# Will this change to a Trainium2 kernel pass its check?

The kernel runs 3 model parts in a row (lintf, moonenc, read2) on the 8 cores of one Trainium2 chip. It is written with Tile and Bass and kept as a source tree under src/, which a build step joins into one file. The check builds it, runs it in the instruction-level simulator with the race detector on, and compares the outputs with a reference. The source before the change passes.

## The change

~~~diff
--- a/src/common/arena.py
+++ b/src/common/arena.py
@@ -3,11 +3,11 @@
 SIZE = {BF: 2, F32: 4}
 REGIONS = {
     "const": (0, 6400),
-    "mail": (6400, 2048),
-    "moon": (8448, 63232),
-    "table": (71680, 55296),
-    "flip": (126976, 55296),
-    "live": (182272, 30560),
+    "mail": (6400, 3136),
+    "moon": (9536, 63232),
+    "table": (72768, 55296),
+    "flip": (128064, 55296),
+    "live": (183360, 29472),
 }
 TOTAL = 212832
 BANKS = 8
--- a/src/common/norms.py
+++ b/src/common/norms.py
@@ -32,14 +32,17 @@
     nc.vector.scalar_tensor_tensor(
         t.shift[:rows, n:n + 1], t.mv[:rows, n, 0:1], -1.0, t.root[:rows, n:n + 1], op0=Alu.mult, op1=Alu.mult
     ).then_inc(k.shift, 1)
-def scale(k, n, h, x, rows, pool=False):
+def scale(k, n, h, x, rows, engine):
     nc, t = k.nc, k.norm
     root, minus = t.root[:rows, n:n + 1], t.shift[:rows, n:n + 1]
-    (nc.gpsimd if pool else nc.scalar).wait_ge(k.shift, n + 1)
-    if pool:
-        nc.gpsimd.tensor_scalar(h, x, root, minus, op0=Alu.mult, op1=Alu.add).then_inc(k.scaled, 1)
+    if engine is nc.vector:
+        engine.drain()
     else:
-        nc.scalar.activation(h, x, Act.Identity, bias=minus, scale=root).then_inc(k.scaled, 1)
+        engine.wait_ge(k.shift, n + 1)
+    if engine is nc.scalar:
+        engine.activation(h, x, Act.Identity, bias=minus, scale=root).then_inc(k.scaled, 1)
+    else:
+        engine.tensor_scalar(h, x, root, minus, op0=Alu.mult, op1=Alu.add).then_inc(k.scaled, 1)
 def finish(k, done, count, *tensors):
     t = k.norm
     done[(k.stat, count)] = [t.st, t.mv, t.root, t.power, *tensors]
--- a/src/common/warm.py
+++ b/src/common/warm.py
@@ -1,9 +1,9 @@
 from src.common.core import whole
-def inline(k, bank, count):
+def inline(k, bank, count, blocks=4):
     ident = k.const.ident
-    wide = ident[:].rearrange("p (o n) -> p o n", o=1).to_broadcast([128, 4, 128])
+    wide = ident[:].rearrange("p (o n) -> p o n", o=1).to_broadcast([128, blocks, 128])
     for _ in range(count):
-        put = k.nc.tensor.matmul(k.banks[bank][:].rearrange("p (o n) -> p o n", o=4), ident[:], wide, start=True, stop=True)
+        put = k.nc.tensor.matmul(k.banks[bank][:, :128 * blocks].rearrange("p (o n) -> p o n", o=blocks), ident[:], wide, start=True, stop=True)
     return put
 def run(k, bank, count):
     done = {}
--- a/src/lintf/finish.py
+++ b/src/lintf/finish.py
@@ -16,8 +16,8 @@
     with k.tc.tile_critical(name="lintf_finish", done=done):
         half(k, t, 0, done)
         k.nc.tensor.nop().then_inc(k.pace, 1)
-        k.nc.vector.drain()
-        k.nc.vector.tensor_copy(x[:], t.y0[0][:, :416]).then_inc(k.e0, 1)
+        k.nc.scalar.wait_ge(k.mm_d, 1)
+        k.nc.scalar.copy(x[:], t.y0[0][:, :416]).then_inc(k.e0, 1)
         done[(k.e0, 1)] = [t.y0[0], x]
         whole(done)
 def second(k, t):
--- a/src/lintf/norm1.py
+++ b/src/lintf/norm1.py
@@ -7,7 +7,7 @@
         norms.shift(k, i - 1, 128)
         if i >= 4:
             k.nc.gpsimd.wait_ge(k.flip, i - 3)
-        norms.scale(k, i - 1, t.h[:, (i - 1) % 3, :], t.x[i - 1][:], 128, pool=True)
+        norms.scale(k, i - 1, t.h[:, (i - 1) % 3, :], t.x[i - 1][:], 128, k.nc.gpsimd)
 def flip(k, t, i):
     k.nc.tensor.wait_ge(k.scaled, i + 1)
     if i >= 4:
--- a/src/lintf/outproj.py
+++ b/src/lintf/outproj.py
@@ -21,7 +21,7 @@
     nc, n = k.nc, k.norm
     norms.gather(k, 0, 2, OWN, EPS)
     norms.shift(k, 0, OWN)
-    norms.scale(k, 0, t.h2[:, :512], t.res[:, :512], OWN)
+    norms.scale(k, 0, t.h2[:, :512], t.res[:, :512], OWN, nc.scalar)
     nc.vector.drain()
     nc.vector.tensor_scalar(t.h2[:, 512:], t.res[:, 512:], n.root[:OWN, 0:1], n.shift[:OWN, 0:1],
                             op0=Alu.mult, op1=Alu.add).then_inc(k.e0, 1)
--- a/src/lintf/plan.py
+++ b/src/lintf/plan.py
@@ -24,10 +24,10 @@
         ("mix", "live", 13856, (128, 6, 128), BF),
         ("mixT", "mail", 0, (128, 8, 6, 16), BF),
         ("mixA", "live", 16928, (128, 8, 96), BF),
-        ("res", "live", 24640, (96, 1024), F32),
+        ("res", "live", 24448, (96, 1024), F32),
         *((f"h2T{c}", "mail", 768 * c, (128, 4, 96), BF) for c in range(2)),
-        ("xr", "live", 18496, (96, 1024), BF),
-        ("h2", "live", 20544, (96, 1024), BF),
+        ("xr", "live", 18304, (96, 1024), BF),
+        ("h2", "live", 20352, (96, 1024), BF),
         *((f"y0_{c}", "flip", 16384 + 1024 * c, (96, 512), BF) for c in range(2)),
     ])
     t.x = [getattr(t, f"x{i}") for i in range(6)]
--- a/src/moonenc/enter.py
+++ b/src/moonenc/enter.py
@@ -50,10 +50,10 @@
     k.nc.gpsimd.memset(t.hd_q[:, :, HEAD:AUG], 0.0).then_inc(k.e0, 1)
     k.nc.gpsimd.wait_ge(k.mm, 3)
     k.nc.gpsimd.memset(t.qM[:], 0.0).then_inc(k.e1, 1)
-def run(k, t, l):
+def run(k, t, l, rows):
     nc, done, c, b = k.nc, {}, k.const, k.banks
     with k.tc.tile_critical(name=f"moon_enter{l}", done=done):
-        norm.run(k, t, "moonenc_g_a", l, 0, 0, 0)
+        norm.run(k, t, rows[:, :WIDTH], "moonenc_g_a", l, 0, 0, 0, 14)
         clear(k, t)
         norm.ready(k, 0, 0)
         for n in range(3):
@@ -68,7 +68,7 @@
         rest(k, t, 1)
         flip(k, t, 1)
         keep_queries(k, t)
-        norms.finish(k, done, 1, t.x)
+        norms.finish(k, done, 1, rows)
         done[(k.flip, 4)] = [t.h, t.hd_k, t.hd_q, c.ident, b[3], b[4], b[5], b[6], b[7]]
         done[(k.flip_a, 1)] = [b[7]]
         done[(k.flip_a, 2)] = [t.kT, b[3]]
--- a/src/moonenc/layer.py
+++ b/src/moonenc/layer.py
@@ -2,9 +2,9 @@
 from src.common.core import BF
 from src.moonenc import enter
 from src.moonenc import attend as second
-def enter_and_share(k, t, l):
+def enter_and_share(k, t, l, rows):
     with exchange.open_(k, 3, t.kA, t.vA) as cc:
-        enter.run(k, t, l)
+        enter.run(k, t, l, rows)
         keys = exchange.gather(cc, 0, t.kA[:], t.kT[:], "R p k t -> S p R k t")
         values = 0
         for i in range(6):
--- a/src/moonenc/mlp.py
+++ b/src/moonenc/mlp.py
@@ -17,7 +17,7 @@
                            Act.Gelu_apprx_tanh).then_inc(k.mm_a, 1)
 def run(k, t, l):
     nc = k.nc
-    norm.run(k, t, "moonenc_g_m", l, 6, 5, 1)
+    norm.run(k, t, t.x[:], "moonenc_g_m", l, 6, 5, 1, 9)
     norm.ready(k, 5, 1)
     nc.scalar.preload_act_table(Act.Gelu_apprx_tanh)
     for g in range(3):
--- a/src/moonenc/norm.py
+++ b/src/moonenc/norm.py
@@ -1,14 +1,13 @@
 from src.common import constants, flips, norms, warm
 from src.moonenc.config import EPS, KP, KT, OWN
-WARM = 9
 BANKS = (7, 5)
-def run(k, t, gain, l, flipped, left_a, left_d):
+def run(k, t, x, gain, l, flipped, left_a, left_d, idle):
     nc = k.nc
     gains = constants.column(k, gain, 4 * l)
-    norms.stats(k, 0, t.x[:], OWN, EPS)
+    norms.stats(k, 0, x, OWN, EPS)
     norms.shift(k, 0, OWN)
-    norms.scale(k, 0, t.h[:], t.x[:], OWN)
-    warm.inline(k, 6, WARM)
+    norms.scale(k, 0, t.h[:], x, OWN, nc.vector)
+    warm.inline(k, 6, idle)
     nc.tensor.wait_ge(k.scaled, 1)
     for g in range(2):
         nc.tensor.wait_ge((k.flip_a, k.flip_d)[g], (left_a, left_d)[g])
--- a/src/moonenc/plan.py
+++ b/src/moonenc/plan.py
@@ -21,15 +21,15 @@
         ("inv", "live", 13344, (96, 8), F32),
         ("qT", "live", 13376, (128, 8, 96), BF),
         ("h", "live", 14912, (96, 416), BF),
-        ("hT", "live", 16064, (128, 4, 96), BF),
+        ("hT", "live", 15872, (128, 4, 96), BF),
         ("qM", "live", 14912, (128, 8, 96), BF),
-        ("x", "live", 16832, (96, 416), F32),
-        ("turn", "live", 18496, (96, 4, 8, 16, 2), F32),
-        ("kB", "live", 18496, (128, 4, 6, 128), BF),
-        ("gT", "live", 18496, (128, 13, 96), BF),
-        ("pT", "live", 24640, (128, 8, 3, 96), BF),
-        ("tab", "live", 29248, (96, 2, 16, 2), F32),
-        ("raw", "live", 29504, (96, 2, 16), BF),
+        ("x", "live", 16640, (96, 416), F32),
+        ("turn", "live", 18304, (96, 4, 8, 16, 2), F32),
+        ("kB", "live", 18304, (128, 4, 6, 128), BF),
+        ("gT", "live", 18304, (128, 13, 96), BF),
+        ("pT", "live", 24448, (128, 8, 3, 96), BF),
+        ("tab", "live", 29056, (96, 2, 16, 2), F32),
+        ("raw", "live", 29312, (96, 2, 16), BF),
         ("mix", "live", 0, (96, 416), BF),
         ("mT", "live", 832, (KP, 4, 96), BF),
         ("y1", "live", 14912, (96, 416), BF),
--- a/src/moonenc/scores.py
+++ b/src/moonenc/scores.py
@@ -1,10 +1,12 @@
-from src.common import flips
+from src.common import flips, warm
 from src.common.core import Alu, AX
 from src.moonenc.config import HEAD, OWN, PAD
 def multiply(k, t, n):
     p, u, half = n // 4, n % 2, n // 2 % 2
     if n >= 3:
         k.nc.tensor.wait_ge(k.score_d, n - 2)
+    if n % 2 == 0:
+        warm.inline(k, n % 3, 1, blocks=3)
     out = k.banks[n % 3][:OWN, :384].rearrange("p (r t) -> p r t", r=4)
     k.nc.tensor.matmul(out, t.qT[:, 2 * p + u, :], t.kA[:, 4 * half:4 * half + 4, p, :], start=True, stop=True).then_inc(k.score, 1)
     if n == 8:
--- a/src/read2/plan.py
+++ b/src/read2/plan.py
@@ -17,20 +17,20 @@
         ("hid", "moon", 21760, (128, 192), BF),
         ("hidT", "moon", 22144, (96, 2, 128), BF),
         ("xT", "mail", 1664, (128, 5, 16), BF),
-        ("xA", "moon", 22816, (128, 8, 5, 16), BF),
+        ("xA", "mail", 1856, (128, 8, 5, 16), BF),
         ("xK", "moon", 24096, (128, 5, 128), BF),
         ("sq", "moon", 25376, (128, 5, 128), BF),
         ("yT", "mail", 0, (128, 8, 5, 16), BF),
-        ("yA", "moon", 27936, (128, 8, 5, 16), BF),
+        ("yA", "mail", 1856, (128, 8, 5, 16), BF),
         ("z", "moon", 29216, (128, 5, 16), F32),
-        ("zT", "mail", 1824, (128, 5, 16), BF),
-        ("hA", "moon", 29696, (128, 8, 5, 16), BF),
+        ("zT", "mail", 1664, (128, 5, 16), BF),
+        ("hA", "mail", 1856, (128, 8, 5, 16), BF),
         ("hf", "moon", 30976, (128, 6, 128), BF),
         ("mx", "moon", 32512, (128, GROUPS), F32),
         ("sums", "moon", 32576, (128, GROUPS), F32),
         ("neg", "moon", 32640, (128, 4), F32),
         ("alpha", "moon", 32672, (128, 4), F32),
-        ("st", "mail", 1984, (128, 2), F32),
+        ("st", "mail", 1824, (128, 2), F32),
         ("sA", "moon", 32736, (128, 8, 2), F32),
         ("wt", "moon", 32800, (128, 8), F32),
         ("all", "moon", 32832, (128, 8), F32),
--- a/src/schedule.py
+++ b/src/schedule.py
@@ -38,13 +38,13 @@
     moonenc_prepare.run(k, mt)
     lintf.finish(k, lt, mt.x)
     n = weights.run("load_table4", n, tables[4:], pace=3)
-    moonenc.enter_and_share(k, mt, 0)
+    moonenc.enter_and_share(k, mt, 0, lt.y0[0])
     lintf.rest(k, lt)
     y0 = lintf.keep_rows(k, lt)
     table.run(k, rt, 3)
     moonenc.attend(k, mt, 0)
     n = weights.run("load_moon1", n, moonenc_plan.mlp_loads(mt, ins, 1) + tables[:2] + moonenc_plan.qkvo_loads(mt, ins, 1), pace=4)
-    moonenc.enter_and_share(k, mt, 1)
+    moonenc.enter_and_share(k, mt, 1, mt.x)
     table.run(k, rt, 4)
     table.run(k, rt, 5)
     moonenc.attend(k, mt, 1)
~~~

## Review

The diff moves arena regions, switches the moon norm scale to the vector engine, adds warm matmuls in scores, and passes lintf y0 rows into moon_enter0. In what order does src/schedule.py run the blocks, and where do enter_and_share, lintf.finish and lintf.rest stand?

~~~text
$ cat -n src/schedule.py | sed -n '1,64p'
1	from src.common import constants, core, exchange, norms, stream, warm
2	from src.lintf import layer as lintf
3	from src.lintf import plan as lintf_plan
4	from src.moonenc import layer as moonenc
5	from src.moonenc import plan as moonenc_plan
6	from src.moonenc import prepare as moonenc_prepare
7	from src.read2 import layer as read2
8	from src.read2 import plan as read2_plan
9	from src.read2 import table
10	def run(tc, ins, outs):
11	    k = core.Core(tc)
12	    k.const, k.norm = constants.place(k), norms.place(k)
13	    lt, mt, rt = lintf_plan.place(k), moonenc_plan.place(k), read2_plan.place(k)
14	    with tc.manual_schedule():
15	        program(k, lt, mt, rt, ins, outs)
16	    k.close()
17	def program(k, lt, mt, rt, ins, outs):
18	    weights = stream.Stream(k)
19	    tables = read2_plan.table_loads(rt, ins)
20	    weights.vectors("load_vectors", constants.early_loads(k.const, ins))
21	    n = weights.run("load_first", 0, lintf_plan.first_loads(lt, ins), queues=2)
22	    pid = k.nc.sync.partition_id()
23	    norms.prepare(k)
24	    constants.prepare(k)
25	    n = weights.run("load_lintf", n, lintf_plan.later_loads(lt, ins) + moonenc_plan.qkvo_loads(mt, ins, 0))
26	    small = lintf_plan.own_loads(lt, ins, pid) + constants.late_loads(k.const, ins) + moonenc_plan.angle_loads(mt, ins, pid)
27	    n = weights.run("load_small", n, small)
28	    lintf.attend_and_share(k, lt)
29	    warm.run(k, 3, 9)
30	    constants.turn_late(k)
31	    lintf.project_and_share(k, lt)
32	    warm.run(k, 4, 20)
33	    up, dn = moonenc_plan.mlp_loads(mt, ins, 0)[:2], moonenc_plan.mlp_loads(mt, ins, 0)[2:]
34	    n = weights.run("load_moon0", n, up, pace=1)
35	    n = weights.run("load_table2", n, dn + tables[2:4], pace=2)
36	    lintf.expand_and_share(k, lt)
37	    table.run(k, rt, 2)
38	    moonenc_prepare.run(k, mt)
39	    lintf.finish(k, lt, mt.x)
40	    n = weights.run("load_table4", n, tables[4:], pace=3)
41	    moonenc.enter_and_share(k, mt, 0)
42	    lintf.rest(k, lt)
43	    y0 = lintf.keep_rows(k, lt)
44	    table.run(k, rt, 3)
45	    moonenc.attend(k, mt, 0)
46	    n = weights.run("load_moon1", n, moonenc_plan.mlp_loads(mt, ins, 1) + tables[:2] + moonenc_plan.qkvo_loads(mt, ins, 1), pace=4)
47	    moonenc.enter_and_share(k, mt, 1)
48	    table.run(k, rt, 4)
49	    table.run(k, rt, 5)
50	    moonenc.attend(k, mt, 1)
51	    n = weights.run("load_read", n, read2_plan.mlp_loads(rt, ins), pace=5)
52	    read2.fold(k, rt)
53	    read2.enter_and_share(k, rt, mt.x)
54	    moonenc.round_rows(k, mt)
55	    table.run(k, rt, 0)
56	    read2.gate_and_share(k, rt)
57	    table.run(k, rt, 1)
58	    read2.sum_and_share(k, rt)
59	    warm.run(k, 4, 16)
60	    every = read2.read_and_share(k, rt, [y0, mt.y1])
61	    for rows, out in zip(every, outs):
62	        exchange.store_rows(k, rows, out)
63	    warm.run(k, 2, 16)
64	    read2.finish(k, rt, outs[2])
~~~

The schedule passes mt.x to lintf.finish as the destination that the change now fills from the scalar engine. Which engine writes y0, which semaphores are raised in lintf_finish, and what does half() do?

~~~text
$ cat -n src/lintf/finish.py | sed -n '1,27p'
1	from src.common.core import Alu, whole
2	from src.lintf.config import OWN
3	def half(k, t, c, done):
4	    nc, cols = k.nc, slice(512 * c, 512 * c + 512)
5	    out = k.banks[c][:OWN, :]
6	    nc.tensor.matmul(out, k.const.ones[:1, :OWN], k.const.b_mdown[:, cols], start=True, stop=False)
7	    for r in range(8):
8	        put = nc.tensor.matmul(out, k.const.ident[:OWN, :OWN], t.part[:, r, cols], start=False, stop=r == 7)
9	    put.then_inc(k.mm, 1)
10	    nc.vector.wait_ge(k.mm, 1)
11	    nc.vector.tensor_tensor(t.y0[c][:], out, t.res[:, cols], op=Alu.add).then_inc(k.mm_d, 1)
12	    done[(k.mm, 1)] = [t.part, k.const.ones, k.const.b_mdown, k.const.ident, k.banks[c]]
13	    done[(k.mm_d, 1)] = [t.y0[c], t.res, k.banks[c]]
14	def first(k, t, x):
15	    done = {}
16	    with k.tc.tile_critical(name="lintf_finish", done=done):
17	        half(k, t, 0, done)
18	        k.nc.tensor.nop().then_inc(k.pace, 1)
19	        k.nc.vector.drain()
20	        k.nc.vector.tensor_copy(x[:], t.y0[0][:, :416]).then_inc(k.e0, 1)
21	        done[(k.e0, 1)] = [t.y0[0], x]
22	        whole(done)
23	def second(k, t):
24	    done = {}
25	    with k.tc.tile_critical(name="lintf_rest", done=done):
26	        half(k, t, 1, done)
27	        whole(done)
~~~

Whether scale on the vector engine is ordered behind the statistics is open so far. Which engines run stats and shift, and which semaphores do stats, shift and scale raise and wait for?

~~~text
$ cat -n src/common/norms.py | sed -n '1,48p'
1	from src.common.core import Act, Alu, F32
2	def place(k):
3	    return k.arena.place_all("norm", [
4	        ("st", "const", 5824, (128, 6, 2, 6), F32),
5	        ("mv", "const", 6112, (128, 6, 2), F32),
6	        ("root", "const", 6176, (128, 6), F32),
7	        ("shift", "const", 6208, (128, 6), F32),
8	        ("power", "const", 6240, (128, 1), F32),
9	    ])
10	def prepare(k):
11	    k.nc.vector.memset(k.norm.power[:], -0.5)
12	def piece(k, n, c, x, rows):
13	    k.nc.vector.bn_stats(k.norm.st[:rows, n, c, :], x)
14	def gather(k, n, parts, rows, eps):
15	    nc, t = k.nc, k.norm
16	    nc.vector.drain()
17	    nc.vector.bn_aggr(t.mv[:rows, n, :], t.st[:rows, n, :parts, :])
18	    nc.vector.drain()
19	    nc.vector.tensor_scalar_add(t.root[:rows, n:n + 1], t.mv[:rows, n, 1:2], eps).then_inc(k.stat, 1)
20	    nc.gpsimd.wait_ge(k.stat, n + 1)
21	    nc.gpsimd.tensor_tensor(t.root[:rows, n:n + 1], t.root[:rows, n:n + 1], t.power[:rows, :], op=Alu.pow).then_inc(k.rsq, 1)
22	def stats(k, n, x, rows, eps):
23	    width = x.shape[-1]
24	    parts = 2 if width > 512 else 1
25	    step = width // parts
26	    for c in range(parts):
27	        piece(k, n, c, x[:, c * step:(c + 1) * step], rows)
28	    gather(k, n, parts, rows, eps)
29	def shift(k, n, rows):
30	    nc, t = k.nc, k.norm
31	    nc.vector.wait_ge(k.rsq, n + 1)
32	    nc.vector.scalar_tensor_tensor(
33	        t.shift[:rows, n:n + 1], t.mv[:rows, n, 0:1], -1.0, t.root[:rows, n:n + 1], op0=Alu.mult, op1=Alu.mult
34	    ).then_inc(k.shift, 1)
35	def scale(k, n, h, x, rows, pool=False):
36	    nc, t = k.nc, k.norm
37	    root, minus = t.root[:rows, n:n + 1], t.shift[:rows, n:n + 1]
38	    (nc.gpsimd if pool else nc.scalar).wait_ge(k.shift, n + 1)
39	    if pool:
40	        nc.gpsimd.tensor_scalar(h, x, root, minus, op0=Alu.mult, op1=Alu.add).then_inc(k.scaled, 1)
41	    else:
42	        nc.scalar.activation(h, x, Act.Identity, bias=minus, scale=root).then_inc(k.scaled, 1)
43	def finish(k, done, count, *tensors):
44	    t = k.norm
45	    done[(k.stat, count)] = [t.st, t.mv, t.root, t.power, *tensors]
46	    done[(k.rsq, count)] = [t.root, t.power]
47	    done[(k.shift, count)] = [t.mv, t.root, t.shift]
48	    done[(k.scaled, count)] = [t.root, t.shift, *tensors]
~~~

The change moves res, xr and h2 down in lintf and grows the mail region. Which lintf tiles lie in mail, flip and live, and where do they end?

~~~text
$ cat -n src/lintf/plan.py | sed -n '1,52p'
1	import concourse.bass as bass
2	from src.common.core import BF, F32
3	def place(k):
4	    t = k.arena.place_all("lintf", [
5	        *((f"x{i}", "table", 2048 * i, (128, 1024), BF) for i in range(6)),
6	        ("hT", "table", 12288, (128, 8, 768), BF),
7	        ("w_qkv", "table", 24576, (128, 3, 8, 128), BF),
8	        ("h", "table", 30720, (128, 3, 1024), BF),
9	        ("elu", "table", 36864, (128, 4, 384), F32),
10	        ("w_g", "table", 43008, (128, 3, 8, 128), BF),
11	        ("row", "table", 49152, (1, 1, 128), F32),
12	        ("rows", "table", 49664, (1, 2, 128), BF),
13	        ("w_o", "flip", 0, (128, 8, 1024), BF),
14	        ("w_up", "flip", 16384, (128, 8, 512), BF),
15	        ("w_dn", "flip", 24576, (128, 4, 1024), BF),
16	        *((f"h2A{c}", "flip", 32768 + 6144 * c, (128, 8, 4, 96), BF) for c in range(2)),
17	        ("hidT", "flip", 45056, (128, 4, 6, 128), BF),
18	        ("qT", "flip", 51200, (128, 768), BF),
19	        ("kT", "flip", 52736, (128, 768), BF),
20	        ("part", "flip", 0, (96, 8, 1024), BF),
21	        ("sT", "live", 0, (128, 2, 2688), BF),
22	        *((f"yp{i}", "live", 2048 * i, (128, 1024), BF) for i in range(6)),
23	        ("va", "live", 12288, (128, 6, 2, 65), BF),
24	        ("mix", "live", 13856, (128, 6, 128), BF),
25	        ("mixT", "mail", 0, (128, 8, 6, 16), BF),
26	        ("mixA", "live", 16928, (128, 8, 96), BF),
27	        ("res", "live", 24640, (96, 1024), F32),
28	        *((f"h2T{c}", "mail", 768 * c, (128, 4, 96), BF) for c in range(2)),
29	        ("xr", "live", 18496, (96, 1024), BF),
30	        ("h2", "live", 20544, (96, 1024), BF),
31	        *((f"y0_{c}", "flip", 16384 + 1024 * c, (96, 512), BF) for c in range(2)),
32	    ])
33	    t.x = [getattr(t, f"x{i}") for i in range(6)]
34	    t.y0 = [t.y0_0, t.y0_1]
35	    t.h2A, t.h2T = [t.h2A0, t.h2A1], [t.h2T0, t.h2T1]
36	    t.yp = [getattr(t, f"yp{i}") for i in range(6)]
37	    return t
38	def first_loads(t, ins):
39	    x = ins["lintf_x"]
40	    loads = [(t.x[i], t.x[i][:], x[128 * i:128 * i + 128, :]) for i in range(6)]
41	    for j, n in enumerate(("w_q", "w_k", "w_v")):
42	        loads.append((t.w_qkv, t.w_qkv[:, j], ins["lintf_" + n].rearrange("(p k) n -> p k n", p=128)))
43	    return loads
44	def later_loads(t, ins):
45	    loads = []
46	    for w, n, order, parts in ((t.w_o, "w_o", "(k p)", 4), (t.w_up, "w_mup", "(p k)", 2), (t.w_dn, "w_mdown", "(k p)", 2)):
47	        src = ins["lintf_" + n].rearrange(f"{order} n -> p k n", p=128)
48	        step = src.shape[1] // parts
49	        loads += [(w, w[:, c * step:(c + 1) * step, :], src[:, c * step:(c + 1) * step, :]) for c in range(parts)]
50	    return loads
51	def own_loads(t, ins, pid):
52	    return [(t.xr, t.xr[16 * i:16 * i + 16, :], ins["lintf_x"][bass.ds(pid * 16 + 128 * i, 16), :]) for i in range(6)]
~~~

norms.shift and the vector scale share one engine, while stats also runs its power step on gpsimd; lintf's plan puts mixA at live 16928 with 8*96*2=1536 bytes, end 18464, and the change puts xr at 18304, so 160 bytes overlap. How does the arena treat overlapping tiles?

~~~text
$ cat -n src/common/arena.py | sed -n '1,34p'
1	from concourse import mybir
2	BF, F32 = mybir.dt.bfloat16, mybir.dt.float32
3	SIZE = {BF: 2, F32: 4}
4	REGIONS = {
5	    "const": (0, 6400),
6	    "mail": (6400, 2048),
7	    "moon": (8448, 63232),
8	    "table": (71680, 55296),
9	    "flip": (126976, 55296),
10	    "live": (182272, 30560),
11	}
12	TOTAL = 212832
13	BANKS = 8
14	class Arena:
15	    def __init__(self, nc):
16	        self.nc, self.base, self.placed = nc, -(-nc.sbuf_base // 32) * 32, {}
17	        self.slab = nc.sbuf_tensor("slab", [128, TOTAL // 4], F32)
18	        self.slab.__enter__()
19	    def close(self):
20	        self.slab.__exit__(None, None, None)
21	    def place(self, name, region, at, shape, dtype):
22	        first, size = REGIONS[region]
23	        need = SIZE[dtype]
24	        for n in shape[1:]:
25	            need *= n
26	        assert at % 32 == 0 and at + need <= size, f"{name}: {at} + {need} bytes in {region} ({size})"
27	        assert name not in self.placed, name
28	        self.placed[name] = self.nc.alloc_sbuf_tensor_at(name, list(shape), dtype, offset=self.base + first + at)
29	        return self.placed[name]
30	    def place_all(self, prefix, rows):
31	        out = type(prefix, (), {})()
32	        for name, region, at, shape, dtype in rows:
33	            setattr(out, name, self.place(f"{prefix}_{name}", region, at, shape, dtype))
34	        return out
~~~

The arena checks alignment, a region's end and that a name is new, but no overlap, so overlap is allowed. Whether xr and mixA are live together decides the 160-byte overlap. Which lines in src/ write and read xr, mixA, h2 and res?

~~~text
$ grep -rnE '\b(xr|mixA|res|h2|mixT|h2T|y0)\b' src
src/schedule.py:43:    y0 = lintf.keep_rows(k, lt)
src/schedule.py:60:    every = read2.read_and_share(k, rt, [y0, mt.y1])
src/read2/layer.py:35:    k.nc.scalar.dma_start(out=out[:, :], in_=t.res[:])
src/read2/merge.py:27:        nc.scalar.copy(t.res[:, :512], b[0][:]).then_inc(k.mm_a, 1)
src/read2/merge.py:29:        nc.vector.tensor_copy(t.res[:, 512:], b[1][:, :WIDTH - 512]).then_inc(k.mm_d, 1)
src/read2/merge.py:34:        done[(k.mm_a, 1)] = [t.res, b[0]]
src/read2/merge.py:35:        done[(k.mm_d, 1)] = [t.res, b[1]]
src/read2/plan.py:41:        ("res", "mail", 0, (128, 576), BF),
src/lintf/mix.py:41:    dst = t.mixT[:, :, 3 * c:3 * c + 3, :].rearrange("p s i a -> p i s a")
src/lintf/layer.py:6:    with exchange.open_(k, 1, t.mixA) as cc:
src/lintf/layer.py:8:        gain = exchange.scatter(cc, 0, t.mixA[:], t.mixT[:].rearrange("p s i a -> p s (i a)"), "R p S t -> S p R t")
src/lintf/layer.py:9:        exchange.arrived(cc, 0, gain, t.mixA)
src/lintf/layer.py:13:        gains = [exchange.gather(cc, c, t.h2A[c][:], t.h2T[c][:], "R p k t -> S p R k t") for c in range(2)]
src/lintf/layer.py:31:        k.nc.sync.dma_start(out=rows[:, 512 * c:512 * c + 512], in_=t.y0[c][:])
src/lintf/plan.py:25:        ("mixT", "mail", 0, (128, 8, 6, 16), BF),
src/lintf/plan.py:26:        ("mixA", "live", 16928, (128, 8, 96), BF),
src/lintf/plan.py:27:        ("res", "live", 24640, (96, 1024), F32),
src/lintf/plan.py:28:        *((f"h2T{c}", "mail", 768 * c, (128, 4, 96), BF) for c in range(2)),
src/lintf/plan.py:29:        ("xr", "live", 18496, (96, 1024), BF),
src/lintf/plan.py:30:        ("h2", "live", 20544, (96, 1024), BF),
src/lintf/plan.py:34:    t.y0 = [t.y0_0, t.y0_1]
src/lintf/plan.py:35:    t.h2A, t.h2T = [t.h2A0, t.h2A1], [t.h2T0, t.h2T1]
src/lintf/plan.py:52:    return [(t.xr, t.xr[16 * i:16 * i + 16, :], ins["lintf_x"][bass.ds(pid * 16 + 128 * i, 16), :]) for i in range(6)]
src/lintf/outproj.py:9:            k.nc.tensor.matmul(k.banks[c][:OWN, :], t.mixA[:, r, :], t.w_o[:, r, cols], start=r == 0, stop=False)
src/lintf/outproj.py:17:        k.nc.vector.tensor_tensor(t.res[:, cols], k.banks[c][:OWN, :], t.xr[:, cols], op=Alu.add).then_inc(k.mm_d, 1)
src/lintf/outproj.py:19:        norms.piece(k, 0, c, t.res[:, cols], OWN)
src/lintf/outproj.py:24:    norms.scale(k, 0, t.h2[:, :512], t.res[:, :512], OWN)
src/lintf/outproj.py:26:    nc.vector.tensor_scalar(t.h2[:, 512:], t.res[:, 512:], n.root[:OWN, 0:1], n.shift[:OWN, 0:1],
src/lintf/outproj.py:33:        flips.flip(k, FLIP_BANKS[g], [t.h2[:, n::KT] for n in range(4 * g, 4 * g + 4)], OWN).then_inc(k.flip, 1)
src/lintf/outproj.py:41:            put = flips.gain_out(engine, t.h2T[g][:, n - 4 * g, :], k.half(FLIP_BANKS[g])[:, (n - 4 * g) * OWN:(n - 4 * g + 1) * OWN],
src/lintf/outproj.py:53:        norms.finish(k, done, 1, t.res)
src/lintf/outproj.py:54:        done[(k.mm, 2)] = [t.mixA, t.w_o, c.ones, c.b_o, b[0], b[1]]
src/lintf/outproj.py:55:        done[(k.mm_d, 2)] = [t.xr, t.res, b[0], b[1]]
src/lintf/outproj.py:56:        done[(k.e0, 1)] = [t.res, t.h2, k.norm.root, k.norm.shift]
src/lintf/outproj.py:57:        done[(k.flip, 2)] = [t.h2, c.ident, b[2], b[3], b[4]]
src/lintf/outproj.py:58:        done[(k.flip_a, 1)] = [t.h2T[0], c.late_f, b[2]]
src/lintf/outproj.py:59:        done[(k.flip_d, 1)] = [t.h2T[1], c.late_f, b[3]]
src/lintf/finish.py:11:    nc.vector.tensor_tensor(t.y0[c][:], out, t.res[:, cols], op=Alu.add).then_inc(k.mm_d, 1)
src/lintf/finish.py:13:    done[(k.mm_d, 1)] = [t.y0[c], t.res, k.banks[c]]
src/lintf/finish.py:20:        k.nc.vector.tensor_copy(x[:], t.y0[0][:, :416]).then_inc(k.e0, 1)
(42 lines in all)
~~~

lintf's projection uses mixA and xr in src/lintf/outproj.py, with its scale call among the changed lines. In which order do its matmul, residual addition and norm run, and which tile_critical sections hold them?

~~~text
$ cat -n src/lintf/outproj.py | sed -n '1,60p'
1	from src.common import constants, flips, norms, warm
2	from src.common.core import Alu, whole
3	from src.lintf.config import EPS, KT, OWN
4	FLIP_BANKS = (2, 3)
5	def multiply(k, t):
6	    for c in range(2):
7	        cols = slice(512 * c, 512 * c + 512)
8	        for r in range(8):
9	            k.nc.tensor.matmul(k.banks[c][:OWN, :], t.mixA[:, r, :], t.w_o[:, r, cols], start=r == 0, stop=False)
10	        k.nc.tensor.matmul(k.banks[c][:OWN, :], k.const.ones[:1, :OWN], k.const.b_o[:, cols], start=False, stop=True).then_inc(k.mm, 1)
11	        if c == 0:
12	            k.nc.tensor.nop().then_inc(k.pace, 1)
13	def residual(k, t):
14	    for c in range(2):
15	        cols = slice(512 * c, 512 * c + 512)
16	        k.nc.vector.wait_ge(k.mm, c + 1)
17	        k.nc.vector.tensor_tensor(t.res[:, cols], k.banks[c][:OWN, :], t.xr[:, cols], op=Alu.add).then_inc(k.mm_d, 1)
18	        k.nc.vector.drain()
19	        norms.piece(k, 0, c, t.res[:, cols], OWN)
20	def normalize(k, t):
21	    nc, n = k.nc, k.norm
22	    norms.gather(k, 0, 2, OWN, EPS)
23	    norms.shift(k, 0, OWN)
24	    norms.scale(k, 0, t.h2[:, :512], t.res[:, :512], OWN)
25	    nc.vector.drain()
26	    nc.vector.tensor_scalar(t.h2[:, 512:], t.res[:, 512:], n.root[:OWN, 0:1], n.shift[:OWN, 0:1],
27	                            op0=Alu.mult, op1=Alu.add).then_inc(k.e0, 1)
28	def flip(k, t):
29	    nc = k.nc
30	    nc.tensor.wait_ge(k.scaled, 1)
31	    nc.tensor.wait_ge(k.e0, 1)
32	    for g in range(2):
33	        flips.flip(k, FLIP_BANKS[g], [t.h2[:, n::KT] for n in range(4 * g, 4 * g + 4)], OWN).then_inc(k.flip, 1)
34	def keep(k, t):
35	    nc = k.nc
36	    gain, bias = constants.column(k, "lintf_g_m"), constants.column(k, "lintf_b_m")
37	    nc.scalar.wait_ge(k.flip, 1)
38	    nc.vector.wait_ge(k.flip, 2)
39	    for g, engine in enumerate((nc.scalar, nc.vector)):
40	        for n in range(4 * g, 4 * g + 4):
41	            put = flips.gain_out(engine, t.h2T[g][:, n - 4 * g, :], k.half(FLIP_BANKS[g])[:, (n - 4 * g) * OWN:(n - 4 * g + 1) * OWN],
42	                                 gain[:, n:n + 1], bias[:, n:n + 1])
43	        put.then_inc((k.flip_a, k.flip_d)[g], 1)
44	def run(k, t):
45	    done, c, b = {}, k.const, k.banks
46	    with k.tc.tile_critical(name="lintf_project", done=done):
47	        multiply(k, t)
48	        residual(k, t)
49	        normalize(k, t)
50	        warm.inline(k, 4, 10)
51	        flip(k, t)
52	        keep(k, t)
53	        norms.finish(k, done, 1, t.res)
54	        done[(k.mm, 2)] = [t.mixA, t.w_o, c.ones, c.b_o, b[0], b[1]]
55	        done[(k.mm_d, 2)] = [t.xr, t.res, b[0], b[1]]
56	        done[(k.e0, 1)] = [t.res, t.h2, k.norm.root, k.norm.shift]
57	        done[(k.flip, 2)] = [t.h2, c.ident, b[2], b[3], b[4]]
58	        done[(k.flip_a, 1)] = [t.h2T[0], c.late_f, b[2]]
59	        done[(k.flip_d, 1)] = [t.h2T[1], c.late_f, b[3]]
60	        whole(done)
~~~

outproj.py lines 9 and 17 read mixA and xr in one section, so both must hold data together. The grep placed mixA's writer in lintf/layer.py line 8, and the order against the xr load is still to be seen. Is the scatter inside attend_and_share, ahead of project_and_share?

~~~text
$ cat -n src/lintf/layer.py | sed -n '1,32p'
1	from src.common import exchange
2	from src.common.core import BF
3	from src.lintf import attend, mlp, outproj
4	from src.lintf import finish as last
5	def attend_and_share(k, t):
6	    with exchange.open_(k, 1, t.mixA) as cc:
7	        attend.run(k, t)
8	        gain = exchange.scatter(cc, 0, t.mixA[:], t.mixT[:].rearrange("p s i a -> p s (i a)"), "R p S t -> S p R t")
9	        exchange.arrived(cc, 0, gain, t.mixA)
10	def project_and_share(k, t):
11	    with exchange.open_(k, 2, *t.h2A) as cc:
12	        outproj.run(k, t)
13	        gains = [exchange.gather(cc, c, t.h2A[c][:], t.h2T[c][:], "R p k t -> S p R k t") for c in range(2)]
14	        for c in range(2):
15	            exchange.arrived(cc, c, gains[c], t.h2A[c])
16	def expand_and_share(k, t):
17	    with exchange.open_(k, 2, t.part) as cc:
18	        mlp.run(k, t)
19	        gain = 0
20	        for i in range(6):
21	            gain += exchange.scatter(cc, 0, t.part[16 * i:16 * i + 16], t.yp[i][:], "R (S a) n -> S a R n", sent=1)
22	        exchange.arrived(cc, 0, gain, t.part)
23	        exchange.left(k, cc, 1, 6, *t.yp)
24	def finish(k, t, x):
25	    last.first(k, t, x)
26	def rest(k, t):
27	    last.second(k, t)
28	def keep_rows(k, t):
29	    rows = k.nc.dram_tensor("y0_mine", [96, 1024], BF)
30	    for c in range(2):
31	        k.nc.sync.dma_start(out=rows[:, 512 * c:512 * c + 512], in_=t.y0[c][:])
32	    return rows
~~~

layer.py shows the scatter into mixA in lintf.attend_and_share, after load_small. Do the docs tell what a simulated read of bytes that changed owner gives?

~~~text
$ grep -rnE '[Uu]ninit|poison|0xFF fill|stale (tensor|tile)|different tensor|owned by|previous tensor' docs
(library or docs, not printed)
~~~

The docs grep pointed to memories/02-psum.md line 170 on PSUM bytes written by a different tensor. Does the passage around it say how reads by another tensor are treated, also for SBUF?

~~~text
$ cat -n docs/trainium-docs/memories/02-psum.md | sed -n '158,178p'
(library or docs, not printed)
~~~

The passage did not state SBUF reads of replaced bytes; line 170 of 02-psum.md has the simulator raise where a start=False matmul would add onto PSUM bytes that another tensor wrote last. The xr overlap should fire; read2's mail tiles and the scores body stay open. Does the changed kernel stop at the read of xr?

## Verdict

1. The change moves lintf xr from live 18496 to 18304 and leaves mixA at 16928 (lintf/plan.py 26, 29). mixA needs 8*96*2=1536 bytes and ends at 18464: 32 bytes below the old xr, but 160 bytes inside the new one, 80 bf16 columns.
2. arena.py 26 checks only alignment and the region's end, so the placement is accepted.
3. xr is loaded by load_small (schedule.py 26-27). The scatter into mixA follows in attend_and_share (28; lintf/layer.py 6-9).
4. lintf_project reads mixA (outproj.py 9) and then xr (17), with no reload of xr between in schedule.py 28-31. The residual's first 80 columns are mixA's bytes. This should fire.
5. Vector scale: shift and scale stand on one engine with a drain between; closed in norms.py. lintf_finish: the copy waits for mm_d, which the addition raises (finish.py 11); closed.
6. Open: read2's shared xA, yA, hA in mail, and the warm matmuls in scores.
7. The report is likely a read of another tensor's bytes; if the simulator does not track owners, wrong values would follow.

Forecast: bad read.

## The check

~~~text
tile_stack_lintf_moonenc_read2.py: 43 modules, 1718 lines
E   concourse.bass_interp.WorkerFailure: Worker process crashed during simulation: 1 (exit code 1), 2 (exit code 1), 3 (exit code 1), 4 (exit code 1), 5 (exit code 1), 6 (exit code 1), 7 (exit code 1), 8 (exit code 1)
E   Worker 1 raised RuntimeError: Attempt to read data for sbuf tensor timed_kernel/lintf_xr_148 (id: 61) accessed memory that's potentially conflicting with
E     - timed_kernel/lintf_mixA_144 (debug: Some(OpDebugInfo(OpDebugInfoData { op_name: None, tensorizer_id: None, filename: Some("tile_stack_lintf_moonenc_read2.py"), lineno: Some(31), bass_funcname: Some("common_arena__Arena.place"), kernel_name: Some("test_tile_stack_lintf_moonenc_read2:timed_kernel"), 
E    [len(self.mem_ids) = 152]
E   caused by RuntimeError: in instruction I-958: OpDebugInfo(OpDebugInfoData { op_name: None, tensorizer_id: None, filename: Some("tile_stack_lintf_moonenc_read2.py"), lineno: Some(633), bass_funcname: Some("lintf_outproj__residual"), kernel_name: Some("test_tile_stack_lintf_moonenc_read2:timed_kernel"), 
E   (The other workers' errors are in this exception's `raised`, and on stderr.)
1 failed
~~~

## Finding the cause

The run stopped at xr reading bytes of mixA, as the overlap of 160 bytes says. A place for mixA below 16928 is to be chosen; which tiles in src/ lie in the live region beside 16736 to 18272?

~~~text
$ grep -rnE '"live"' src
src/common/arena.py:10:    "live": (183360, 29472),
src/moonenc/plan.py:16:        ("kA", "live", 0, (128, 8, 4, 96), BF),
src/moonenc/plan.py:17:        ("vA", "live", 6144, (128, 6, 8, 53), BF),
src/moonenc/plan.py:18:        ("hd_k", "live", 11232, (96, 8, 64), BF),
src/moonenc/plan.py:19:        ("hd_q", "live", 12256, (96, 8, 64), BF),
src/moonenc/plan.py:20:        ("mx", "live", 13280, (96, 8, 2), F32),
src/moonenc/plan.py:21:        ("inv", "live", 13344, (96, 8), F32),
src/moonenc/plan.py:22:        ("qT", "live", 13376, (128, 8, 96), BF),
src/moonenc/plan.py:23:        ("h", "live", 14912, (96, 416), BF),
src/moonenc/plan.py:24:        ("hT", "live", 15872, (128, 4, 96), BF),
src/moonenc/plan.py:25:        ("qM", "live", 14912, (128, 8, 96), BF),
src/moonenc/plan.py:26:        ("x", "live", 16640, (96, 416), F32),
src/moonenc/plan.py:27:        ("turn", "live", 18304, (96, 4, 8, 16, 2), F32),
src/moonenc/plan.py:28:        ("kB", "live", 18304, (128, 4, 6, 128), BF),
src/moonenc/plan.py:29:        ("gT", "live", 18304, (128, 13, 96), BF),
src/moonenc/plan.py:30:        ("pT", "live", 24448, (128, 8, 3, 96), BF),
src/moonenc/plan.py:31:        ("tab", "live", 29056, (96, 2, 16, 2), F32),
src/moonenc/plan.py:32:        ("raw", "live", 29312, (96, 2, 16), BF),
src/moonenc/plan.py:33:        ("mix", "live", 0, (96, 416), BF),
src/moonenc/plan.py:34:        ("mT", "live", 832, (KP, 4, 96), BF),
src/moonenc/plan.py:35:        ("y1", "live", 14912, (96, 416), BF),
src/lintf/plan.py:21:        ("sT", "live", 0, (128, 2, 2688), BF),
src/lintf/plan.py:22:        *((f"yp{i}", "live", 2048 * i, (128, 1024), BF) for i in range(6)),
src/lintf/plan.py:23:        ("va", "live", 12288, (128, 6, 2, 65), BF),
src/lintf/plan.py:24:        ("mix", "live", 13856, (128, 6, 128), BF),
src/lintf/plan.py:26:        ("mixA", "live", 16928, (128, 8, 96), BF),
src/lintf/plan.py:27:        ("res", "live", 24448, (96, 1024), F32),
src/lintf/plan.py:29:        ("xr", "live", 18304, (96, 1024), BF),
src/lintf/plan.py:30:        ("h2", "live", 20352, (96, 1024), BF),
~~~

The offset of mixA is set in lintf/plan.py, and the failing read is the residual's. What does check.log say of the reader, and does it name further tensors beside mixA that conflict with xr?

~~~text
$ grep -rnE 'potentially conflicting|timed_kernel/[a-z0-9_]+ \(|uninitialized' check.log
33:RuntimeError: Attempt to read data for sbuf tensor timed_kernel/lintf_xr_148 (id: 61) accessed memory that's potentially conflicting with
53:RuntimeError: Attempt to read data for sbuf tensor timed_kernel/lintf_xr_148 (id: 61) accessed memory that's potentially conflicting with
73:RuntimeError: Attempt to read data for sbuf tensor timed_kernel/lintf_xr_148 (id: 61) accessed memory that's potentially conflicting with
93:RuntimeError: Attempt to read data for sbuf tensor timed_kernel/lintf_xr_148 (id: 61) accessed memory that's potentially conflicting with
113:RuntimeError: Attempt to read data for sbuf tensor timed_kernel/lintf_xr_148 (id: 61) accessed memory that's potentially conflicting with
133:RuntimeError: Attempt to read data for sbuf tensor timed_kernel/lintf_xr_148 (id: 61) accessed memory that's potentially conflicting with
153:RuntimeError: Attempt to read data for sbuf tensor timed_kernel/lintf_xr_148 (id: 61) accessed memory that's potentially conflicting with
173:RuntimeError: Attempt to read data for sbuf tensor timed_kernel/lintf_xr_148 (id: 61) accessed memory that's potentially conflicting with
190:E   Worker 1 raised RuntimeError: Attempt to read data for sbuf tensor timed_kernel/lintf_xr_148 (id: 61) accessed memory that's potentially conflicting with
~~~

lintf's mix ends at 13856+6*128*2=15392 and xr starts at 18304, so 16736 to 18272 holds mixA clear of both. The nine matches in check.log show xr as the reader; they name no conflicting tensor, not even mixA. Does the kernel pass with mixA moved by the same 192 bytes as its neighbours?

The message names a read of lintf_xr in residual() (outproj.py line 17) whose bytes were last written through lintf_mixA. The change moved xr from live 18496 to 18304 in lintf/plan.py but left mixA at 16928. mixA takes 8*96*2=1536 bytes and ends at 18464, so 18304 to 18464 belongs to both. load_small fills xr first (schedule.py lines 26 and 27); the scatter of attend_and_share (lintf/layer.py line 8) then writes mixA over the first 160 bytes of each xr row. lintf_project multiplies by mixA and adds xr, which finds mixA's bytes. The line that set it off is the new xr offset without the matching shift of mixA by 192 bytes.

~~~diff
--- a/src/lintf/plan.py
+++ b/src/lintf/plan.py
@@ -23,7 +23,7 @@
         ("va", "live", 12288, (128, 6, 2, 65), BF),
         ("mix", "live", 13856, (128, 6, 128), BF),
         ("mixT", "mail", 0, (128, 8, 6, 16), BF),
-        ("mixA", "live", 16928, (128, 8, 96), BF),
+        ("mixA", "live", 16736, (128, 8, 96), BF),
         ("res", "live", 24448, (96, 1024), F32),
         *((f"h2T{c}", "mail", 768 * c, (128, 4, 96), BF) for c in range(2)),
         ("xr", "live", 18304, (96, 1024), BF),
~~~

mixA then spans 16736 to 18272, above mix and 32 bytes below xr, so the read of xr should find its own bytes. The kernel likely passes; the shared mail tiles of read2 and the warm matmuls in scores are among the parts not yet verified.

~~~text
tile_stack_lintf_moonenc_read2.py: 43 modules, 1718 lines
E   concourse.bass_interp.WorkerRaceCondition: Worker process crashed during simulation: 1 (exit code 1), 2 (exit code 1), 3 (exit code 1), 4 (exit code 1), 5 (exit code 1), 6 (exit code 1), 7 (exit code 1), 8 (exit code 1)
E   Worker 1 raised bass_rust.RaceCondition: Multi-core race on timed_kernel/read_yA_222: prior op issued by core 0, current op issued by core 3 (detected on core 0)
E   WRITE(timed_kernel/read_yA_222) without proper synchronization with prior op READ(timed_kernel/read_xA_218) which is core 0 DVE instruction #215, but this WRITE is only synchronized with core 0 DVE instructions through #209.
E   Prior Instruction I-2877 : DVE TensorCopy wait:S[DMAHOSTGEN0_88]>=64 out=[dt.bfloat16@timed_kernel/read_xK_219_set:[[640, 128], [1, 640]]] in=[dt.bfloat16@timed_kernel/read_xA_218_set:[[640, 128], [16, 5], [80, 8], [1, 16]]]  update:S[e0]++1 layer=timed_kernel
E   Current Instruction I-2934 :  PL RemoteDMABroadcastHostgenTriggerAnt wait:S[monotonic_255]>=R[Pool_monotonic_255_cnt] out=[dt.bfloat16@timed_kernel/read_yA_222_set:[[640, 128], [1, 640]]] in=[dt.bfloat16@timed_kernel/read_yT_221_set:[[640, 128], [1, 640]]] contiguous_bytes=160 remote_sem=146 remote_sem_name=collective_4_88 local_sem_update=SyncUpdate(sync_type='semaphore', id=155, ant_name='DMAHOSTGEN1_88', update_mode='sem-add-imm', update_value=16, update_reg=None) src_stride_d=160 src_stride_i=262144 src_stride_j=0 dst_stride_s=160 dst_stride_i=262144 dst_stride_j=0 dim_i=128 dim_j=1 dst_shared=False cce=0 cce_dtype=0 replica_group_size=8 port_peer_only=False  layer=timed_kernel
E   Prior READ AP: PhysicalAccessPattern(ap=[[640, 128], [16, 5], [80, 8], [1, 16]], offset=0, dtype=dt.bfloat16, dynamic_ap_info=None, memref='timed_kernel/read_xA_218', memsetref='timed_kernel/read_xA_218_set', shape_register=None, bass_ap=None)
E   Current WRITE AP: PhysicalAccessPattern(ap=[[640, 128], [1, 80]], offset=240, dtype=dt.bfloat16, dynamic_ap_info=None, memref='timed_kernel/read_yA_222', memsetref='timed_kernel/read_yA_222_set', shape_register=None, bass_ap=None)
E   Shadow view of prior READ:1667
E   Shadow view of current WRITE:1662
E   Prior Instruction Traceback:
E     File "test_sim_stack_lintf_moonenc_read2.py", line 1161, in test_tile_stack_lintf_moonenc_read2
E       _rtest()
E     File "test_sim_stack_lintf_moonenc_read2.py", line 867, in test_tile_stack_lintf_moonenc_read2
E       _ret = tile_stack_lintf_moonenc_read2_kernel(tc, ins, outs)
E     File "src/main.py:13, in tile_stack_lintf_moonenc_read2_kernel
E       schedule__run(tc, ins, outs)
E     File "src/schedule.py:15, in schedule__run
E       schedule__program(k, lt, mt, rt, ins, outs)
E     File "src/schedule.py:56, in schedule__program
E       read2_layer__gate_and_share(k, rt)
E     File "src/read2/layer.py:13, in read2_layer__gate_and_share
E       read2_gate__run(k, t)
E     File "src/read2/gate.py:53, in read2_gate__run
E       read2_gate__hidden(k, t)
E     File "src/read2/gate.py:16, in read2_gate__hidden
E       nc.vector.tensor_copy(t.xK[:].rearrange("p k (r a) -> p k r a", r=8), t.xA[:].rearrange("p r k a -> p k r a")).then_inc(k.e0, 1)
E   Current Instruction Traceback:
E     File "test_sim_stack_lintf_moonenc_read2.py", line 1161, in test_tile_stack_lintf_moonenc_read2
E       _rtest()
E     File "test_sim_stack_lintf_moonenc_read2.py", line 867, in test_tile_stack_lintf_moonenc_read2
E       _ret = tile_stack_lintf_moonenc_read2_kernel(tc, ins, outs)
E     File "src/main.py:13, in tile_stack_lintf_moonenc_read2_kernel
E       schedule__run(tc, ins, outs)
E     File "src/schedule.py:15, in schedule__run
E       schedule__program(k, lt, mt, rt, ins, outs)
E     File "src/schedule.py:56, in schedule__program
E       read2_layer__gate_and_share(k, rt)
E     File "src/read2/layer.py:14, in read2_layer__gate_and_share
E       gain = common_exchange__scatter(cc, 0, t.yA[:], t.yT[:], "R p S k a -> S p R k a")
E     File "src/common/exchange.py:7, in common_exchange__scatter
...
E       trigger = self.tc.nc.gpsimd.remote_dma_broadcast_einops(
E     File "concourse/bass.py", line 830, in remote_dma_broadcast_einops
E   (The other workers' errors are in this exception's `raised`, and on stderr.)
1 failed
~~~

The move cured the xr read; the run now reports core 3 writing yA on core 0 with nothing ordering it behind the copy of xA at gate.py line 16. Which places do xA, yA, hA and the other mail tiles have in read2?

~~~text
$ cat -n src/read2/plan.py | sed -n '1,56p'
1	from src.common.core import BF, F32
2	from src.read2.config import GROUP, GROUPS, PAIRS
3	def place(k):
4	    t = k.arena.place_all("read", [
5	        *((f"tab{q}", "table", 9216 * q, (128, 8, 576), BF) for q in range(PAIRS)),
6	        *((f"wide{q}", "flip", 9216 * q, (128, 4, 1024), BF) for q in range(PAIRS)),
7	        *((f"last{q}", "flip", 9216 * q + 8192, (128, 512), BF) for q in range(PAIRS)),
8	        ("P", "moon", 0, (128, 3, 512), BF),
9	        ("PT", "moon", 3072, (128, 3, 4, 128), BF),
10	        ("acc", "moon", 6144, (128, 576), F32),
11	        ("o", "mail", 0, (128, 576), BF),
12	        ("diag", "moon", 9600, (128, 8, 128), BF),
13	        ("w_gu", "moon", 13312, (128, 5, 2, 192), BF),
14	        ("w_dn", "moon", 17152, (96, 2, 640), BF),
15	        ("x2", "moon", 19712, (16, 640), BF),
16	        ("sg", "moon", 20992, (128, 192), F32),
17	        ("hid", "moon", 21760, (128, 192), BF),
18	        ("hidT", "moon", 22144, (96, 2, 128), BF),
19	        ("xT", "mail", 1664, (128, 5, 16), BF),
20	        ("xA", "mail", 1856, (128, 8, 5, 16), BF),
21	        ("xK", "moon", 24096, (128, 5, 128), BF),
22	        ("sq", "moon", 25376, (128, 5, 128), BF),
23	        ("yT", "mail", 0, (128, 8, 5, 16), BF),
24	        ("yA", "mail", 1856, (128, 8, 5, 16), BF),
25	        ("z", "moon", 29216, (128, 5, 16), F32),
26	        ("zT", "mail", 1664, (128, 5, 16), BF),
27	        ("hA", "mail", 1856, (128, 8, 5, 16), BF),
28	        ("hf", "moon", 30976, (128, 6, 128), BF),
29	        ("mx", "moon", 32512, (128, GROUPS), F32),
30	        ("sums", "moon", 32576, (128, GROUPS), F32),
31	        ("neg", "moon", 32640, (128, 4), F32),
32	        ("alpha", "moon", 32672, (128, 4), F32),
33	        ("st", "mail", 1824, (128, 2), F32),
34	        ("sA", "moon", 32736, (128, 8, 2), F32),
35	        ("wt", "moon", 32800, (128, 8), F32),
36	        ("all", "moon", 32832, (128, 8), F32),
37	        ("tiny", "moon", 32864, (128, 4), F32),
38	        ("ms", "moon", 32896, (128, 1), F32),
39	        ("rstd", "moon", 32928, (128, 1), F32),
40	        ("oA", "moon", 38272, (128, 8, 576), BF),
41	        ("res", "mail", 0, (128, 576), BF),
42	    ])
43	    for name in ("tab", "wide", "last"):
44	        setattr(t, name, [getattr(t, f"{name}{q}") for q in range(PAIRS)])
45	    return t
46	def mlp_loads(t, ins):
47	    out = []
48	    for j, n in enumerate(("w_gate", "w_up")):
49	        src = ins["read2_" + n]
50	        out.append((t.w_gu, t.w_gu[:, :4, j, :], src[:512].rearrange("(k p) n -> p k n", p=128)))
51	        out.append((t.w_gu, t.w_gu[:64, 4, j, :], src[512:]))
52	    src = ins["read2_w_down"].rearrange("(k p) n -> p k n", p=96)
53	    return out + [(t.w_dn, t.w_dn[:, :, :576], src), (t.w_dn, t.w_dn[:, :, 576:], src[:, :, 512:])]
54	def table_loads(t, ins):
55	    rows = 2 * GROUP
56	    return [(t.tab[q], t.tab[q][:], ins["read2_table"][rows * q:rows * q + rows].rearrange("(p b) n -> p b n", p=128)) for q in range(PAIRS)]
~~~

schedule.py lines 53 to 58 run the read2 exchanges for xA, yA and hA one behind another. Around which bodies do the exchanges for xA, yA and hA open, so that the handshake may precede the last read of the earlier tile?

~~~text
$ cat -n src/read2/layer.py | sed -n '1,35p'
1	from src.common import exchange
2	from src.common.core import BF
3	from src.read2 import enter, gate, gather, merge, readout
4	def fold(k, t):
5	    gate.fold(k, t)
6	def enter_and_share(k, t, x):
7	    with exchange.open_(k, 1, t.xA) as cc:
8	        enter.run(k, t, x)
9	        gain = exchange.gather(cc, 0, t.xA[:], t.xT[:], "R p k a -> S p R k a")
10	        exchange.arrived(cc, 0, gain, t.xA)
11	def gate_and_share(k, t):
12	    with exchange.open_(k, 1, t.yA) as cc:
13	        gate.run(k, t)
14	        gain = exchange.scatter(cc, 0, t.yA[:], t.yT[:], "R p S k a -> S p R k a")
15	        exchange.arrived(cc, 0, gain, t.yA)
16	def sum_and_share(k, t):
17	    with exchange.open_(k, 1, t.hA) as cc:
18	        gather.run(k, t)
19	        gain = exchange.gather(cc, 0, t.hA[:], t.zT[:], "R p k a -> S p R k a")
20	        exchange.arrived(cc, 0, gain, t.hA)
21	def read_and_share(k, t, rows):
22	    every = [k.nc.dram_tensor(f"rows{n}", [8, *one.shape], BF) for n, one in enumerate(rows)]
23	    with exchange.open_(k, 2 + len(rows), t.sA, t.oA, *every) as cc:
24	        readout.run(k, t)
25	        for n, one in enumerate(rows):
26	            gain = exchange.gather(cc, 2 + n, every[n][:], one[:], "R p n -> S R p n")
27	            exchange.arrived(cc, 2 + n, gain, every[n])
28	        stats = exchange.gather(cc, 0, t.sA[:], t.st[:], "R p n -> S p R n")
29	        parts = exchange.gather(cc, 1, t.oA[:], t.o[:], "R p n -> S p R n")
30	        exchange.arrived(cc, 0, stats, t.sA)
31	        exchange.arrived(cc, 1, parts, t.oA)
32	    return every
33	def finish(k, t, out):
34	    merge.run(k, t)
35	    k.nc.scalar.dma_start(out=out[:, :], in_=t.res[:])
~~~

gate.py line 16 copies xA into xK on the vector engine and is the prior read of the report. What else reads xA in gate.py?

~~~text
$ cat -n src/read2/gate.py | sed -n '1,66p'
1	from src.common import constants, flips
2	from src.common.core import Act, Alu, whole
3	from src.read2 import roots
4	from src.read2.config import HID, KT, rows_of
5	def fold(k, t):
6	    done, gain = {}, constants.column(k, "read2_g_m")
7	    with k.tc.tile_critical(name="read_fold", done=done):
8	        for kk in range(KT):
9	            n, w = rows_of(kk), t.w_gu[:, kk].rearrange("p j n -> p (j n)")
10	            put = k.nc.gpsimd.tensor_scalar(w[:n], w[:n], gain[:n, kk:kk + 1], None, op0=Alu.mult)
11	        k.nc.gpsimd.memset(t.hf[:, KT - 1:, :], 0.0).then_inc(k.e0, 1)
12	        done[(k.e0, 1)] = [t.w_gu, t.hf, k.const.cols]
13	        whole(done)
14	def hidden(k, t):
15	    nc, ps = k.nc, k.banks[0]
16	    nc.vector.tensor_copy(t.xK[:].rearrange("p k (r a) -> p k r a", r=8), t.xA[:].rearrange("p r k a -> p k r a")).then_inc(k.e0, 1)
17	    nc.tensor.wait_ge(k.e0, 1)
18	    for kk in range(KT):
19	        n = rows_of(kk)
20	        put = nc.tensor.matmul(ps[:, :2 * HID], t.xK[:n, kk, :], t.w_gu[:n, kk].rearrange("p j n -> p (j n)"), start=kk == 0, stop=kk == KT - 1)
21	    put.then_inc(k.mm, 1)
22	    nc.vector.drain()
23	    roots.run(k, t, t.xK[:], 1)
24	    nc.scalar.wait_ge(k.rsq, 1)
25	    nc.scalar.wait_ge(k.mm, 1)
26	    nc.scalar.activation(t.sg[:], ps[:, :HID], Act.Silu, scale=t.rstd[:]).then_inc(k.mm_a, 1)
27	    nc.scalar.preload_act_table(Act.Exp)
28	    nc.vector.wait_ge(k.mm_a, 1)
29	    nc.vector.scalar_tensor_tensor(t.hid[:], ps[:, HID:2 * HID], t.rstd[:], t.sg[:], op0=Alu.mult, op1=Alu.mult).then_inc(k.mm_d, 1)
30	def turn(k, t):
31	    nc = k.nc
32	    nc.tensor.wait_ge(k.mm_d, 1)
33	    flips.flip(k, 2, [t.hid[:, 96 * m:96 * m + 96] for m in range(2)], 128).then_inc(k.flip, 1)
34	    nc.scalar.wait_ge(k.flip, 1)
35	    flips.copy_out(nc.scalar, t.hidT[:].rearrange("p m t -> p (m t)"), k.half(2)[:96, :256]).then_inc(k.flip_a, 1)
36	def down(k, t):
37	    nc = k.nc
38	    nc.tensor.wait_ge(k.flip_a, 1)
39	    for kk in range(KT):
40	        out = k.banks[3 + kk // 4][:, 128 * (kk % 4):128 * (kk % 4) + 128]
41	        for m in range(2):
42	            put = nc.tensor.matmul(out, t.w_dn[:, m, 128 * kk:128 * kk + 128], t.hidT[:, m, :], start=m == 0, stop=m == 1)
43	        if kk >= 3:
44	            put.then_inc(k.pv, 1)
45	    for engine, event, first, count in ((nc.vector, k.pv_d, 0, 4), (nc.scalar, k.pv_a, 4, 1)):
46	        engine.wait_ge(k.pv, 1 + first // 4)
47	        src = k.banks[3 + first // 4][:, :128 * count].rearrange("p (k s a) -> p k s a", k=count, s=8)
48	        dst = t.yT[:, :, first:first + count, :].rearrange("p s k a -> p k s a")
49	        flips.copy_out(engine, dst, src).then_inc(event, 1)
50	def run(k, t):
51	    done, b = {}, k.banks
52	    with k.tc.tile_critical(name="read_gate", done=done):
53	        hidden(k, t)
54	        turn(k, t)
55	        down(k, t)
56	        roots.finish(k, t, done, 1)
57	        done[(k.e0, 1)] = [t.xA]
58	        done[(k.mm, 1)] = [t.w_gu, t.xK, b[0]]
59	        done[(k.mm_a, 1)] = [t.sg, t.rstd, b[0]]
60	        done[(k.mm_d, 1)] = [t.sg, t.hid, t.rstd, b[0]]
61	        done[(k.flip, 1)] = [t.hid, k.const.ident, b[2]]
62	        done[(k.flip_a, 1)] = [t.hidT, b[2]]
63	        done[(k.pv, 2)] = [t.w_dn, t.hidT, b[3], b[4]]
64	        done[(k.pv_d, 1)] = [t.yT, b[3]]
65	        done[(k.pv_a, 1)] = [t.yT, b[4]]
66	        whole(done)
~~~

The last readers of xA, yA, hA and of the mail neighbours xT, zT and st decide whether other pairs race too. In which lines of src/ do these names occur?

~~~text
$ grep -rnE '\b(t\.|rt\.)?(xA|yA|hA|sA|xT|zT|yT|st)\b' src/read2
src/read2/layer.py:7:    with exchange.open_(k, 1, t.xA) as cc:
src/read2/layer.py:9:        gain = exchange.gather(cc, 0, t.xA[:], t.xT[:], "R p k a -> S p R k a")
src/read2/layer.py:10:        exchange.arrived(cc, 0, gain, t.xA)
src/read2/layer.py:12:    with exchange.open_(k, 1, t.yA) as cc:
src/read2/layer.py:14:        gain = exchange.scatter(cc, 0, t.yA[:], t.yT[:], "R p S k a -> S p R k a")
src/read2/layer.py:15:        exchange.arrived(cc, 0, gain, t.yA)
src/read2/layer.py:17:    with exchange.open_(k, 1, t.hA) as cc:
src/read2/layer.py:19:        gain = exchange.gather(cc, 0, t.hA[:], t.zT[:], "R p k a -> S p R k a")
src/read2/layer.py:20:        exchange.arrived(cc, 0, gain, t.hA)
src/read2/layer.py:23:    with exchange.open_(k, 2 + len(rows), t.sA, t.oA, *every) as cc:
src/read2/layer.py:28:        stats = exchange.gather(cc, 0, t.sA[:], t.st[:], "R p n -> S p R n")
src/read2/layer.py:30:        exchange.arrived(cc, 0, stats, t.sA)
src/read2/readout.py:9:    nc.vector.tensor_copy(t.xK[:].rearrange("p k (r a) -> p k r a", r=8), t.hA[:].rearrange("p r k a -> p k r a")).then_inc(k.e3, 1)
src/read2/readout.py:81:        nc.vector.scalar_tensor_tensor(t.st[:, 1:2], t.st[:, 1:2], t.alpha[:, c:c + 1], t.tiny[:, c:c + 1], op0=Alu.mult, op1=Alu.add)
src/read2/readout.py:83:        nc.vector.tensor_reduce(t.st[:, 1:2], new, axis=AX.X, op=Alu.add)
src/read2/readout.py:85:        nc.vector.tensor_scalar(t.st[:, 0:1], t.neg[:, c:c + 1], -1.0, None, op0=Alu.mult).then_inc(k.e1, 1)
src/read2/readout.py:133:    done[(k.e3, 6)] = [t.hA, t.xK, t.hf, k.const.cols]
src/read2/readout.py:142:    done[(k.e1, 1)] = [t.st]
src/read2/merge.py:5:    nc.vector.tensor_reduce(t.tiny[:, 0:1], t.sA[:, :, 0], axis=AX.X, op=Alu.max, negate=True).then_inc(k.e0, 1)
src/read2/merge.py:7:    nc.scalar.activation(t.wt[:], t.sA[:, :, 0], Act.Exp, bias=t.tiny[:, 0:1]).then_inc(k.e1, 1)
src/read2/merge.py:9:    nc.vector.tensor_tensor(t.all[:], t.wt[:], t.sA[:, :, 1], op=Alu.mult)
src/read2/merge.py:30:        done[(k.e0, 1)] = [t.sA]
src/read2/merge.py:31:        done[(k.e1, 1)] = [t.sA, t.tiny]
src/read2/merge.py:32:        done[(k.e2, 8)] = [t.sA, t.wt, t.all, t.tiny, t.diag, k.const.ident]
src/read2/gate.py:16:    nc.vector.tensor_copy(t.xK[:].rearrange("p k (r a) -> p k r a", r=8), t.xA[:].rearrange("p r k a -> p k r a")).then_inc(k.e0, 1)
src/read2/gate.py:48:        dst = t.yT[:, :, first:first + count, :].rearrange("p s k a -> p k s a")
src/read2/gate.py:57:        done[(k.e0, 1)] = [t.xA]
src/read2/gate.py:64:        done[(k.pv_d, 1)] = [t.yT, b[3]]
src/read2/gate.py:65:        done[(k.pv_a, 1)] = [t.yT, b[4]]
src/read2/plan.py:19:        ("xT", "mail", 1664, (128, 5, 16), BF),
src/read2/plan.py:20:        ("xA", "mail", 1856, (128, 8, 5, 16), BF),
src/read2/plan.py:23:        ("yT", "mail", 0, (128, 8, 5, 16), BF),
src/read2/plan.py:24:        ("yA", "mail", 1856, (128, 8, 5, 16), BF),
src/read2/plan.py:26:        ("zT", "mail", 1664, (128, 5, 16), BF),
src/read2/plan.py:27:        ("hA", "mail", 1856, (128, 8, 5, 16), BF),
src/read2/plan.py:33:        ("st", "mail", 1824, (128, 2), F32),
src/read2/plan.py:34:        ("sA", "moon", 32736, (128, 8, 2), F32),
src/read2/enter.py:15:        flips.copy_out(nc.vector, t.xT[:].rearrange("p k a -> p (k a)"), k.half(0)[:, :KT * OWN]).then_inc(k.flip_d, 1)
src/read2/enter.py:19:        done[(k.flip_d, 1)] = [t.xT, b[0]]
src/read2/gather.py:5:        nc.vector.tensor_reduce(t.z[:], t.yA[:].rearrange("p r k a -> p k a r"), axis=AX.X, op=Alu.add)
(42 lines in all)
~~~

xA, yA and hA all sit at mail 1856; gate.py reads xA inside the exchange opened for yA, and gather.py reads yA inside the one for hA. When does the handshake at the opening of an exchange let other cores write?

~~~text
$ cat -n lib/concourse/tile.py | sed -n '2268,2347p'
(library or docs, not printed)
~~~

Which accesses of a shared_outs buffer must precede the opening?

~~~text
$ cat -n lib/concourse/tile.py | sed -n '640,692p'
(library or docs, not printed)
~~~

tile.py lines 2342 to 2347 answer the opening: the allocation takes the shared outputs and starts the barrier there, and layer.py opens the exchanges for yA and hA ahead of gate.run and gather.run. No line printed lists every access that must precede it. Does a place of its own for yA let the kernel pass with xA and hA kept in mail?

The message names core 3's remote write of yA on core 0 against core 0's vector copy that reads xA (gate.py line 16). read2/plan.py put xA, yA and hA at the same mail offset 1856. gate_and_share opens the exchange for yA (layer.py line 12) before gate.run reads xA (line 13), and the opening starts the entry barrier. Core 0's signal therefore covers its vector instructions only through #209, while the xA copy is #215, so core 3 may write first. Likely the same holds for hA, since layer.py line 17 opens it before gather.py line 5 reads yA. The lines that set it off are yA's move from moon 27936 to mail 1856 and xA's move to the same offset. xA and hA are never open over each other's body.

~~~diff
--- a/src/read2/plan.py
+++ b/src/read2/plan.py
@@ -21,7 +21,7 @@
         ("xK", "moon", 24096, (128, 5, 128), BF),
         ("sq", "moon", 25376, (128, 5, 128), BF),
         ("yT", "mail", 0, (128, 8, 5, 16), BF),
-        ("yA", "mail", 1856, (128, 8, 5, 16), BF),
+        ("yA", "moon", 27936, (128, 8, 5, 16), BF),
         ("z", "moon", 29216, (128, 5, 16), F32),
         ("zT", "mail", 1664, (128, 5, 16), BF),
         ("hA", "mail", 1856, (128, 8, 5, 16), BF),
~~~

yA spans moon 27936 to 29216, between sq, which ends at 26656, and z at 29216, so neither xA nor hA shares its bytes. The race on yA should go, and the kernel likely passes; xA and hA in mail are likely ordered, since gate reads xA before the exchange for hA opens.

~~~text
tile_stack_lintf_moonenc_read2.py: 43 modules, 1718 lines
Relative error of output 0 in the simulator: 3.072e-03
Relative error of output 1 in the simulator: 3.531e-03
Relative error of output 2 in the simulator: 9.626e-03
1 passed
~~~

The fix was run again with one part left out at a time (lines of the changed kernel):
- src/lintf/plan.py:26: needed; without it: E   concourse.bass_interp.WorkerFailure: Worker process crashed during simulation: 1 (exit code 1), 2 (exit code 1), 3 (exit code 1), 4 (exit code 1), 5 (exit code 1), 6 (exit code 1), 7 (exit code 1)
- src/read2/plan.py:24: needed; without it: E   concourse.bass_interp.WorkerRaceCondition: Worker process crashed during simulation: 1 (exit code 1), 2 (exit code 1), 3 (exit code 1), 4 (exit code 1), 5 (exit code 1), 6 (exit code 1), 7 (exit c

## Why

The change moved xr to live 18304 but left mixA ending at 18464 (src/lintf/plan.py); the scatter wrote mixA over 160 bytes of each loaded xr row, and residual() read them: the first run names both tiles. With mixA at 16736, yA still shared mail 1856 with xA, and gate_and_share opens yA's exchange before gate.py line 16 reads xA. The race report has core 3's write ordered behind core 0's vector instructions only through #209; that read is #215. With yA at moon 27936 the check passed; leaving out either edit failed. That move also parted yA from hA, an overlap no run tested alone.

The first try moved mixA alone, leaving yA on xA's bytes.

In the original and passing versions mixA ends below xr and yA shares no bytes with xA; runs where either pair overlapped failed.

Read before the verdict: src/schedule.py:1-64, src/lintf/finish.py:1-27, src/common/norms.py:1-48, src/lintf/plan.py:1-52, src/common/arena.py:1-34, src/lintf/outproj.py:1-60, src/lintf/layer.py:1-32, docs/trainium-docs/memories/02-psum.md:158-178.
